# Will this change to a Trainium2 kernel pass its check?

The kernel runs 3 model parts in a row (llama1b, internvit, internlm) on the 8 cores of one Trainium2 chip. It is written with Tile and Bass and kept as a source tree under src/, which a build step joins into one file. The check builds it, runs it in the instruction-level simulator with the race detector on, and compares the outputs with a reference. The source before the change passes.

## The change

~~~diff
--- a/src/schedule.py
+++ b/src/schedule.py
@@ -1,3 +1,4 @@
+from concourse import mybir
 from src import orders, steps
 from src.common import consts, rank0, vectors
 from src.common.env import Env
@@ -23,20 +24,21 @@
     pid = nc.sync.partition_id()
     shapes = ("y0_all", [8, 112, 2048]), ("y1_all", [8, 112, 1024]), ("y2_all", [8, 16, 2048])
     y0, y1, y2 = (nc.dram_tensor(name, shape, BF) for name, shape in shapes)
-    with section(e, "layer1"):
-        steps.run_early(e, orders.ATTENTION1 + " " + orders.HIDDEN, pid, start(e))
-        steps.run_late(e, orders.HAND_OVER)
-    with section(e, "layer2"):
-        steps.run_late(e, orders.LAYER2)
-        rank0.send(e, "y0", y0, a.y0[0:112, :], a.y0, [e.at["y0_all"]])
-        steps.run_late(e, orders.LAYER2_END)
-    rank0.store(e, pid, 0, y0)
-    with section(e, "layer3"):
-        before, after = orders.LAYER3.split("Z2")
-        steps.run_late(e, before + "Z2")
-        rank0.send(e, "y1", y1, a.y1[0:112, :], a.y1, [e.at["y1", i] for i in range(3)])
-        steps.run_late(e, after)
-        rank0.send(e, "y2", y2, a.y2[16:32, :], a.y2, [e.at["y2", side, q] for side in range(2) for q in range(2)])
-    rank0.store(e, pid, 1, y1)
-    rank0.store_last(e, pid, y2)
+    with tc.manual_schedule(engines={mybir.EngineType.SP}):
+        with section(e, "layer1"):
+            steps.run_early(e, orders.ATTENTION1 + " " + orders.HIDDEN, pid, start(e))
+            steps.run_late(e, orders.HAND_OVER)
+        with section(e, "layer2"):
+            steps.run_late(e, orders.LAYER2)
+            rank0.send(e, "y0", y0, a.y0[0:112, :], a.y0, [e.at["y0_all"]])
+            steps.run_late(e, orders.LAYER2_END)
+        rank0.store(e, pid, 0, y0)
+        with section(e, "layer3"):
+            before, after = orders.LAYER3.split("Z2")
+            steps.run_late(e, before + "Z2")
+            rank0.send(e, "y1", y1, a.y1[0:112, :], a.y1, [e.at["y1", i] for i in range(3)])
+            steps.run_late(e, after)
+            rank0.send(e, "y2", y2, a.y2[16:32, :], a.y2, [e.at["y2", side, q] for side in range(2) for q in range(2)])
+        rank0.store(e, pid, 1, y1)
+        rank0.store_last(e, pid, y2)
 
~~~

## Review

The change wraps the three layers of src/schedule.py in a manual schedule for the engine SP. This read asks what the unchanged src/schedule.py does around those layers and what it passes to the helpers.

~~~text
$ cat -n src/schedule.py | sed -n '1,60p'
1	from src import orders, steps
2	from src.common import consts, rank0, vectors
3	from src.common.env import Env
4	from src.common.names import BF
5	from src.common.sections import section
6	from src.internlm import plan as lm_plan
7	from src.internvit import plan as iv_plan
8	from src.llama import plan, rotary
9	FIRST_LOADS = 13
10	def start(e):
11	    loads = [*plan.loads(e.ins), *iv_plan.loads(e.ins), *lm_plan.loads(e.ins)]
12	    e.stream.want(*loads[:FIRST_LOADS])
13	    vectors.load_gains(e, ["llama1b_g_a"], e.nc.scalar)
14	    rotary.load(e, 0)
15	    e.nc.scalar.preload_act_table_set(steps.EXP)
16	    rotary.load(e, 1)
17	    consts.fill(e)
18	    rotary.load(e, 2)
19	    return loads[FIRST_LOADS:]
20	def run(tc, ins, outs):
21	    e = Env(tc, ins, outs)
22	    nc, a = tc.nc, e.arena
23	    pid = nc.sync.partition_id()
24	    shapes = ("y0_all", [8, 112, 2048]), ("y1_all", [8, 112, 1024]), ("y2_all", [8, 16, 2048])
25	    y0, y1, y2 = (nc.dram_tensor(name, shape, BF) for name, shape in shapes)
26	    with section(e, "layer1"):
27	        steps.run_early(e, orders.ATTENTION1 + " " + orders.HIDDEN, pid, start(e))
28	        steps.run_late(e, orders.HAND_OVER)
29	    with section(e, "layer2"):
30	        steps.run_late(e, orders.LAYER2)
31	        rank0.send(e, "y0", y0, a.y0[0:112, :], a.y0, [e.at["y0_all"]])
32	        steps.run_late(e, orders.LAYER2_END)
33	    rank0.store(e, pid, 0, y0)
34	    with section(e, "layer3"):
35	        before, after = orders.LAYER3.split("Z2")
36	        steps.run_late(e, before + "Z2")
37	        rank0.send(e, "y1", y1, a.y1[0:112, :], a.y1, [e.at["y1", i] for i in range(3)])
38	        steps.run_late(e, after)
39	        rank0.send(e, "y2", y2, a.y2[16:32, :], a.y2, [e.at["y2", side, q] for side in range(2) for q in range(2)])
40	    rank0.store(e, pid, 1, y1)
41	    rank0.store_last(e, pid, y2)
~~~

The read of src/schedule.py did not show how Tile treats an engine that is scheduled by hand. Which lines of docs/ speak of manual schedules, program order or priorities?

~~~text
$ grep -rnE 'manual_schedule|manual schedul|program order|priority' docs
(library or docs, not printed)
~~~

The grep pointed to lines 110 and 184 to 194 of docs/trainium-docs/programming-models/02-tile.md. Which rules does the page set for a region whose listed engine keeps the order written?

~~~text
$ cat -n docs/trainium-docs/programming-models/02-tile.md | sed -n '160,222p'
(library or docs, not printed)
~~~

src/schedule.py line 3 imports Env from src/common/env.py. What does src/common/env.py set up for the lanes, the stream and the arena?

~~~text
$ cat -n src/common/env.py | sed -n '1,60p'
1	from src.common.arena import Arena
2	from src.common.banks import Banks
3	from src.common.exchange import Exchange
4	from src.common.lanes import Gate, Lane
5	from src.common.places import SLOTS
6	from src.common.stream import Stream
7	class Env:
8	    def __init__(self, tc, ins, outs):
9	        nc = tc.nc
10	        self.tc, self.nc, self.ins, self.outs = tc, nc, ins, outs
11	        self.pe, self.act, self.dve = Lane(tc, nc.tensor, "pe"), Lane(tc, nc.scalar, "act"), Lane(tc, nc.vector, "dve")
12	        self.pool, self.sp = Lane(tc, nc.gpsimd, "pool"), Lane(tc, nc.sync, "sp")
13	        self.lanes = [self.pe, self.act, self.dve, self.pool, self.sp]
14	        self.gates, self.at = [], {}
15	        self.arena = Arena(nc)
16	        self.banks = Banks(nc)
17	        self.stream = Stream(self, self.arena.slots, SLOTS)
18	        self.exchange = Exchange(self)
19	    def gate(self, name, tensors):
20	        g = Gate(self.tc, name, tensors)
21	        self.gates.append(g)
22	        return g
~~~

The read showed that lines 26 to 41 of src/schedule.py send and store y0, y1 and y2 through rank0, which line 2 imports from src/common. Which waits and semaphores stand before the transfers in src/common/rank0.py?

~~~text
$ cat -n src/common/rank0.py | sed -n '1,50p'
1	from concourse.replica_groups import get_cc_xor_peer_info
2	from src.common.rows import first_row
3	ENGINES = {rank: 16 if rank < 4 else 8 for rank in range(1, 8)}
4	ARRIVALS = sum(ENGINES.values())
5	def send(e, name, out, src, tensor, after):
6	    g = e.nc.gpsimd
7	    got, sent = e.gate("got_" + name, [out]), e.gate("sent_" + name, [tensor])
8	    e.pool.wait(*after)
9	    for arm in g.switch_core_id(n=512):
10	        rank = arm.logical % 8
11	        if rank:
12	            to = get_cc_xor_peer_info(arm.logical, rank, node_id_4=arm.node_id_4)
13	            assert bin(to.peer_dma_mask).count("1") == ENGINES[rank]
14	            g.remote_dma(out[rank], src, got.sem, sent.sem, pid=to.peer_pid, routing_id=to.peer_routing_id, dma_engine_mask=to.peer_dma_mask)
15	            g.sem_inc(got.sem, ARRIVALS)
16	            if ENGINES[rank] < 16:
17	                g.sem_inc(sent.sem, 16 - ENGINES[rank])
18	        else:
19	            g.sem_inc(sent.sem, 16)
20	    e.at[name, "got"], e.at[name, "sent"] = got.raise_by(ARRIVALS), sent.raise_by(16)
21	    own = e.gate("own_" + name, [out, tensor])
22	    e.sp.wait(*after)
23	    e.nc.sync.dma_start(out=out[0], in_=src).then_inc(own.sem, 16)
24	    e.at[name, "own"] = own.raise_by(16)
25	def store(e, pid, i, y):
26	    for lo, hi in ((i, 3), (3, 6)):
27	        dst = e.outs[i][128 * (lo - i) : 128 * (hi - i), :].rearrange("(t c r) n -> c t r n", c=8, r=16)
28	        r = first_row(lo)
29	        src = y[:, r : r + 16 * (hi - lo), :].rearrange("c (t r) n -> c t r n", r=16)
30	        e.nc.sync.dma_start(out=dst, in_=src, cond=pid < 1)
31	def store_last(e, pid, y):
32	    e.nc.sync.dma_start(out=e.outs[2][:, :].rearrange("(c i) n -> c i n", i=16), in_=y[0:6], cond=pid < 1)
~~~

src/common/env.py line 6 imports Stream from src/common/stream.py. When does the stream issue a load, and what does it wait for first?

~~~text
$ cat -n src/common/stream.py | sed -n '1,60p'
1	class Stream:
2	    def __init__(self, e, tensors, now):
3	        self.e, self.tensors = e, tensors
4	        self.queue, self.free, self.slot_of, self.mark, self.n = [], [(s, ()) for s in range(now)], {}, {}, 0
5	        self.touched = set()
6	    def want(self, *loads):
7	        self.queue += loads
8	        self.feed()
9	    def feed(self):
10	        e = self.e
11	        while self.queue and self.free:
12	            key, parts = self.queue.pop(0)
13	            s, marks = self.free.pop(0)
14	            self.n += 1
15	            e.sp.wait(*marks)
16	            gate = e.gate(f"load{self.n}", [self.tensors[s]])
17	            for i, (out, src) in enumerate(parts(self.tensors[s])):
18	                if i and key == "w_q":
19	                    gate = e.gate(f"load{self.n}b", [self.tensors[s]])
20	                e.nc.sync.dma_start(out=out, in_=src).then_inc(gate.sem, 16)
21	                self.mark[key] = self.mark[key, i] = gate.raise_by(16)
22	            self.slot_of[key] = s
23	            self.touched.add(s)
24	    def tensor(self, key):
25	        self.touched.add(self.slot_of[key])
26	        return self.tensors[self.slot_of[key]]
27	    def release(self, key, *marks):
28	        self.free.append((self.slot_of[key], marks))
29	        self.feed()
30	    def join(self, slot, *marks):
31	        self.free.append((slot, marks))
32	        self.feed()
~~~

The page showed that a manual region keeps each listed engine's written order and that a waiting instruction holds up what is written after it on its engine. src/schedule.py line 26 opens section from src/common/sections.py. What does section open and list as finished?

~~~text
$ cat -n src/common/sections.py | sed -n '1,60p'
1	from contextlib import contextmanager
2	from src.common.lanes import Gate
3	@contextmanager
4	def section(e, name):
5	    before = {lane.name: lane.count for lane in e.lanes}
6	    e.gates.clear()
7	    e.stream.touched.clear()
8	    e.arena.touched.clear()
9	    done = {}
10	    with e.tc.tile_critical(name=name, done=done):
11	        yield
12	        placed = [t[:] for t in e.arena.touched.values()]
13	        wide = [*placed, e.banks.tensor[:], *(e.stream.tensors[s][:] for s in sorted(e.stream.touched))]
14	        for lane in e.lanes:
15	            if lane.count > before[lane.name]:
16	                end = Gate(e.tc, f"{name}_{lane.name}", [] if lane is e.pool else wide)
17	                lane.wait((lane.sem, lane.count))
18	                lane.eng.sem_inc(end.sem, 1)
19	                done[end.raise_by(1)] = end.tensors
20	        for g in e.gates:
21	            if all(lane.seen.get(g.sem.num, 0) < g.count for lane in e.lanes):
22	                done[g.sem, g.count] = [t[:] for t in g.tensors]
~~~

The grep over docs/ pointed to line 110 of docs/trainium-docs/programming-models/02-tile.md on the scheduler's order. What do lines 105 to 159 say of sections, their entry, done and drains?

~~~text
$ cat -n docs/trainium-docs/programming-models/02-tile.md | sed -n '105,160p'
(library or docs, not printed)
~~~

src/common/sections.py showed that each section is a tile_critical with done, filled from lane ends and unseen gates. src/common/env.py line 3 names src/common/exchange.py. In which places does the exchange send, credit and wait across cores?

~~~text
$ cat -n src/common/exchange.py | sed -n '1,80p'
1	from src.common.names import ALL
2	class Exchange:
3	    def __init__(self, e):
4	        self.e, self.first = e, True
5	    def send(self, name, out, src, tensors, after, repeat=None, rearrange=None, **sizes):
6	        e = self.e
7	        got, sent = e.gate("got_" + name, tensors[:1]), e.gate("sent_" + name, tensors[1:])
8	        e.pool.wait(*after)
9	        extra = dict(bir_kernel_barrier=ALL) if self.first else {}
10	        self.first = False
11	        kind = dict(repeat=repeat) if repeat else dict(rearrange=rearrange)
12	        e.nc.gpsimd.remote_dma_broadcast_einops(out, src, remote_sem=got.sem, local_sem=sent.sem, sizes=sizes or None, **kind, **extra)
13	        e.at[name, "got"] = got.raise_by(16)
14	        e.at[name, "sent"] = sent.raise_by(e.nc.gpsimd.remote_dma_broadcast_local_sem_inc)
15	    def credit(self, name, buffers, after):
16	        e = self.e
17	        gate, said = e.gate("credit_" + name, []), e.gate("said_" + name, [])
18	        e.pool.wait(*after)
19	        word = e.nc.gpsimd.remote_sem_update_broadcast(gate.sem, said.sem, replica_group_size=8, release=buffers)
20	        e.at[name] = gate.raise_by(word.ins.remote_sem_inc())
21	        e.at[name, "sent"] = said.raise_by(word.ins.local_sem_inc())
~~~

By the page, a manual region rejects an nc.any instruction if it orders an engine that this instruction could run on, and src/common/env.py line 12 showed the one Lane for SP. Which lines of src/ use nc.any, tile pools, or wait and mark on the SP lane?

~~~text
$ grep -rnE '\bany\.|tile_pool|issue_after|barrier|manual_dep|\bsp\.|tile_critical|high_priority|TileContext|y[012]_all|schedule' src
src/llama/tail.py:54:    b.free = e.at["y0_all"] = dve.mark(nc.vector.tensor_tensor(out=a.y0[0:n, out], in0=b.f[0:n, :], in1=a.x1[0:n, out], op=OP.add))
src/llama/middle.py:15:    e.sp.wait(e.at["fills"])
src/main.py:2:from src.schedule import run
src/internvit/fold.py:7:    e.sp.wait(*free)
src/schedule.py:24:    shapes = ("y0_all", [8, 112, 2048]), ("y1_all", [8, 112, 1024]), ("y2_all", [8, 16, 2048])
src/schedule.py:31:        rank0.send(e, "y0", y0, a.y0[0:112, :], a.y0, [e.at["y0_all"]])
src/internlm/tail.py:9:        lane.wait(m, e.at["y0_all"])
src/common/rank0.py:22:    e.sp.wait(*after)
src/common/sections.py:10:    with e.tc.tile_critical(name=name, done=done):
src/common/stream.py:15:            e.sp.wait(*marks)
src/common/exchange.py:9:        extra = dict(bir_kernel_barrier=ALL) if self.first else {}
src/steps.py:38:        e.sp.wait(e.at["h0", "got"])
~~~

src/common/stream.py showed loads issued on SP as slots come free. Which lines of src/ release or join slots, or want loads, and so give SP work?

~~~text
$ grep -rnE 'stream\.(want|release|join)' src
src/llama/front.py:21:    e.stream.release(("x", t), turned, squared)
src/llama/front.py:35:        e.stream.release("w_q", e.at["qkv", t])
src/llama/front.py:36:        e.stream.release("w_kv", e.at["qkv", t])
src/llama/attention.py:22:        e.stream.release("w_o", e.at["1part", t, "pe"])
src/llama/hidden.py:15:            e.stream.release(key, banks[-1][1])
src/internvit/down.py:15:        e.stream.release("w2_down", m)
src/internvit/up.py:20:        e.stream.release("w2_up", m)
src/internvit/attention.py:20:        e.stream.release("w2_qkvo", e.at["2part", u, "pe"])
src/schedule.py:12:    e.stream.want(*loads[:FIRST_LOADS])
src/internlm/up.py:17:                e.stream.release(("w3", c, s), m)
src/steps.py:39:        e.stream.want(*held)
src/steps.py:42:        e.stream.join(12, *through)
src/steps.py:43:        e.stream.join(13, *through)
src/steps.py:71:            e.stream.release(("w_down", j), e.at["down"], e.at["h31", "got"])
~~~

The grep over src/ for nc.any and tile pools also showed src/llama/tail.py setting y0_all at line 54. Which sends must arrive before y0_all?

~~~text
$ cat -n src/llama/tail.py | sed -n '1,58p'
1	from src.common import rows
2	from src.common.loads import view
3	from src.common.matmul import share
4	from src.common.names import OP
5	from src.llama.middle import ROWS
6	PIECE_SLOT = (0, 1, 2, 3, 0, 0, 1)
7	PIECE_SENT = ("l0", "l0", "l1", "l1", "r0", "r4", "r0")
8	PIECE_SEND = ("r0", "r0", "r2", "r2", "r4", "r5", "r6")
9	def down(e, t, q, dst, free=()):
10	    e.pe.wait(e.at["product", 15])
11	    pairs = []
12	    for j in range(8):
13	        key = ("w_down", j - j % 2)
14	        w = view(e.stream.tensor(key), [2, 2048])[:, j % 2, 512 * q : 512 * q + 512]
15	        pairs.append((e.arena.hid[:, j, 128 * t : 128 * t + 128], w, e.stream.mark[key]))
16	    e.at["down"], done = share(e, pairs, dst, (e.act, e.dve)[q % 2], free)
17	    return done
18	def left(e, t):
19	    for q in range(2):
20	        e.at["left", t, q] = down(e, t, q, e.arena.partL[:, t - 1, 512 * q : 512 * q + 512])
21	def send_left(e, half):
22	    a, (lo, hi) = e.arena, ((0, 2), (2, 5))[half]
23	    e.exchange.send(f"l{half}", a.recvL[:, lo:hi, :], a.partL[:, lo:hi, :], [a.recvL, a.partL], [e.at["left", hi, q] for q in range(2)], **rows.BY_ROWS)
24	def clear(e):
25	    e.pool.wait(e.at["columns", 1])
26	    e.pool.settle()
27	    e.at["y0 clear"] = e.pool.mark(e.nc.gpsimd.memset(e.arena.y0[32:64, 0:1024], 0.0))
28	    e.pool.settle()
29	def sum_left(e, half):
30	    nc, a, dve, rw = e.nc, e.arena, e.dve, ROWS[half]
31	    dve.wait(e.at["y0 clear"])
32	    for q in range(2):
33	        cols = slice(512 * q, 512 * q + 512)
34	        b = e.banks.next(e.pe)
35	        dve.wait(rows.gather(e, b, [(t, a.recvL[:, t - 1, cols], e.at[f"l{half}", "got"]) for t in ((1, 2), (3, 4, 5))[half]]))
36	        b.free = e.at["y0", half, q] = dve.mark(nc.vector.tensor_tensor(out=a.y0[rw, cols], in0=b.f[rw, :], in1=a.x1[rw, cols], op=OP.add))
37	def right(e, i):
38	    t, side = max(i - 1, 0), min(i, 1)
39	    for q in range(2):
40	        dst = e.arena.partL[:, PIECE_SLOT[i], 512 * q : 512 * q + 512]
41	        e.at["right", i, q] = down(e, t, 2 * side + q, dst, [e.at[PIECE_SENT[i], "sent"]])
42	def send_right(e, lo, hi):
43	    a, s = e.arena, PIECE_SLOT[lo]
44	    after = [e.at["right", hi - 1, q] for q in range(2)] + [e.at["l1", "got"]]
45	    e.exchange.send(f"r{lo}", a.recvR[:, lo:hi, :], a.partL[:, s : s + hi - lo, :], [a.recvR, a.partL], after, **rows.BY_ROWS)
46	def sum_right(e, q):
47	    nc, a, dve = e.nc, e.arena, e.dve
48	    cols = slice(512 * (q % 2), 512 * (q % 2) + 512)
49	    piece = lambda t, i: (t, a.recvR[:, i, cols], e.at[PIECE_SEND[i], "got"])
50	    b = e.banks.next(e.pe)
51	    dve.wait(rows.gather(e, b, [piece(0, 0)] if q < 2 else [piece(t, t + 1) for t in range(6)]))
52	    n, out = 16 if q < 2 else 112, slice(512 * q, 512 * q + 512)
53	    dve.wait(*e.at["normed2", 0], *e.at["normed2", 1])
54	    b.free = e.at["y0_all"] = dve.mark(nc.vector.tensor_tensor(out=a.y0[0:n, out], in0=b.f[0:n, :], in1=a.x1[0:n, out], op=OP.add))
~~~

How a conditional store is lowered stays open. Likely nothing fires: gates, sends and waits keep their code, and the fixed SP order follows the written one.

## Verdict

1. The change fixes the SP order of the layer sections and stores as written (schedule.py 26-41). The y0 store stands before layer3 on SP. Tile keeps its data waits, per the manual-schedule page.
2. Data race on y0: rank0.send raises got_y0 and own_y0 (rank0.py 7-24); sections.py 20-22 lists gates that no lane has waited for, with the DRAM tensor. The store waits through done=, before and after, so its place in the SP order removes no wait.
3. Deadlock weighs most: on core 0 SP may stall at the y0 store, holding the own copies of y1 and y2 behind it (rank0.py 22-23). The store needs peers' y0 sends, written in layer2 after y0_all (tail.py 49-54), fed by r0, r2, r4, r5, r6 and l0, l1. Those sends take marks set earlier (exchange.py 8-14), so they likely need nothing of core 0's layer3. On other cores Pool adds ARRIVALS itself (rank0.py 15). The stall likely costs time alone.
4. Slots: the grep over src/ found no tile_pool, so a pool-slot cycle does not arise from src/.
5. Refusal: that grep found no use of nc.any in src/.
6. Semaphores: section bodies, gates and counts are unchanged.
7. Open: lowering of cond= was not seen; rank0.py 30-32 is unchanged, so likely harmless. Outcome: passes.

Forecast: passes.

## The check

~~~text
tile_stack_llama1b_internvit_internlm.py: 51 modules, 1262 lines
Relative error of output 0 in the simulator: 4.035e-03
Relative error of output 1 in the simulator: 5.367e-03
Relative error of output 2 in the simulator: 6.607e-03
1 passed
~~~

## What the pass rests on

The check passed, with relative errors of 4.035e-03, 5.367e-03 and 6.607e-03, so it agrees with the answer that was given. The wait weighed here is the one that Tile adds to each store from the got gates of rank0.send. Does the kernel fail once src/common/rank0.py line 7 lists no DRAM tensor under that gate?

Line 7 of src/common/rank0.py lists the DRAM tensor under the got gate, so that the done dict of src/common/sections.py makes a store wait for the peers' rows. The manual order puts the y0 store directly behind layer2 on SP, where those rows may still be in flight. With an empty list there, the store should wait for the own gate alone, and its read of rows from ranks 1 to 7 should have no order against the remote DMA writes. The kernel should fail as a data race.

~~~diff
--- a/src/common/rank0.py
+++ b/src/common/rank0.py
@@ -4,7 +4,7 @@
 ARRIVALS = sum(ENGINES.values())
 def send(e, name, out, src, tensor, after):
     g = e.nc.gpsimd
-    got, sent = e.gate("got_" + name, [out]), e.gate("sent_" + name, [tensor])
+    got, sent = e.gate("got_" + name, []), e.gate("sent_" + name, [tensor])
     e.pool.wait(*after)
     for arm in g.switch_core_id(n=512):
         rank = arm.logical % 8
~~~

Data race: the race detector likely stops the run with a RaceCondition on y0_all, y1_all or y2_all of core 0, between a peer's remote DMA write and the SP store that reads it.

~~~text
tile_stack_llama1b_internvit_internlm.py: 51 modules, 1262 lines
E   concourse.bass_interp.WorkerFailure: Worker process crashed during simulation: 1 (exit code 1)
E   Worker 1 raised bass_rust.NonfiniteError: y0_all has 98304 nan elements, 12.5%
E   caused by RuntimeError: in instruction I-5138: OpDebugInfo(OpDebugInfoData { op_name: None, tensorizer_id: None, filename: Some("tile_stack_llama1b_internvit_internlm.py"), lineno: Some(1174), bass_funcname: Some("common_rank0__store"), kernel_name: Some("test_tile_stack_llama1b_internvit_internlm:timed_kernel"), 
1 failed
~~~

## Why

In src/common/rank0.py, line 7 lists y0_all under the gate got_y0, and src/common/sections.py puts a gate that no lane has waited out into the section's done dict. That the y0 store on SP waits for the peers' rows through this entry fits both runs: the changed kernel passed, and with line 7's list emptied, the own gate still listing y0_all, core 0 failed in rank0.store on 98304 NaN elements of y0_all. The edit touched all three sends, and no run tried it without the manual schedule, so the runs do not show whether that schedule moved a store.

The try slipped in naming a RaceCondition: the printed error is a NonfiniteError on y0_all.

Here the kernel passed with each DRAM tensor listed under its got gate, and failed on y0_all once those listings were gone.

Read before the verdict: src/schedule.py:1-60, docs/trainium-docs/programming-models/02-tile.md:160-222, src/common/env.py:1-60, src/common/rank0.py:1-50, src/common/stream.py:1-60, src/common/sections.py:1-60, docs/trainium-docs/programming-models/02-tile.md:105-160, src/common/exchange.py:1-80, src/llama/tail.py:1-58.
